# Will this change to a Trainium2 kernel pass its check?

The kernel runs 4 model parts in a row (eva02, gmlpl, whispd, pythia410) on the 8 cores of one Trainium2 chip. It is written with Tile and Bass and kept as a source tree under src/, which a build step joins into one file. The check builds it, runs it in the instruction-level simulator with the race detector on, and compares the outputs with a reference. The source before the change passes.

## The change

~~~diff
--- a/src/eva02/ffn.py
+++ b/src/eva02/ffn.py
@@ -23,12 +23,15 @@
     s.keep(hid, a.pairs[pair], p.silu[i % 2])
     s.keep(st, w.hid, w.hst)
     return hid, st
+def normalize(env, s, w, mv_ready):
+    wait(env.nc.vector, mv_ready)
+    for i in range(w.n):
+        t = s.dve(env.nc.vector.tensor_scalar(out=w.hid[:, i, :], in0=w.hid[:, i, :], scalar1=w.mv[:, i, 0:1], scalar2=w.mv[:, i, 1:2], op0=Alu.subtract, op1=Alu.mult))
+    s.keep(t, w.mv)
+    return t
 def norm_hidden(env, s, p, k, w, mv_ready, banks, free=None):
     nc, a = env.nc, env.arena
-    wait(nc.vector, mv_ready)
-    for i in range(w.n):
-        t = s.dve(nc.vector.tensor_scalar(out=w.hid[:, i, :], in0=w.hid[:, i, :], scalar1=w.mv[:, i, 0:1], scalar2=w.mv[:, i, 1:2], op0=Alu.subtract, op1=Alu.mult))
-    s.keep(t, w.mv)
+    t = normalize(env, s, w, mv_ready)
     wait(nc.tensor, t, free)
     ready = []
     for j in range(c.FFK):
--- /dev/null
+++ b/src/eva02/pieces.py
@@ -0,0 +1,36 @@
+from concourse.mybir import ActivationFunctionType as Act
+from src.common.section import wait
+from src.common.warm import BANK
+from src.eva02 import config as c
+class Pieces:
+    def __init__(self, env, p, k, w):
+        self.env, self.nc, self.p, self.k, self.w = env, env.nc, p, k, w
+    def down(self, fill):
+        for j in range(c.FFK):
+            fill.add(lambda s, j=j: self.turn_hidden(s, j))
+        for i in range(self.w.n):
+            for h in range(2):
+                fill.add(lambda s, i=i, h=h: self.down_half(s, i, h))
+    def turn_hidden(self, s, j):
+        nc, p, w = self.nc, self.p, self.w
+        ps = self.env.arena.bank16(BANK, w.n * 128, c.FFW)
+        for i in range(w.n):
+            tr = nc.tensor.transpose(ps[:, i * 128:(i + 1) * 128], w.hid[:, i, j * c.FFW:(j + 1) * c.FFW], self.k.ident[:])
+        t = s.pe(tr)
+        wait(nc.scalar, t)
+        u = s.act(nc.scalar.activation(out=w.hidt[:, j, :], in_=ps, func=Act.Identity, scale=p.cols2("g_hid", j), bias=p.cols2("b_hid", j)))
+        s.keep(t, w.hid, self.k.ident)
+        s.keep(u, w.hidt, p.cols2.cols)
+        return u
+    def down_half(self, s, i, h):
+        nc, p, w, cols = self.nc, self.p, self.w, slice(h * 512, (h + 1) * 512)
+        ps = self.env.arena.bank(BANK)
+        for j in range(c.FFK):
+            mm = nc.tensor.matmul(ps, lhsT=w.hidt[:, j, i * 128:(i + 1) * 128], rhs=p.wdown[:, j, cols], start=j == 0, stop=j == c.FFK - 1)
+        t = s.pe(mm)
+        wait(nc.scalar, t)
+        u = s.act(nc.scalar.copy(w.part[:, i, cols], ps))
+        s.keep(t, w.hidt, p.wdown)
+        s.keep(u, w.part)
+        return u
+
--- a/src/eva02/steps.py
+++ b/src/eva02/steps.py
@@ -49,8 +49,9 @@
             free = cols.turn(env, k.ident, s)
             s.keep(free, cols.cols, env.arena.pairs[3])
 def pieces(env, n):
-    with Section(env, "pieces") as s:
-        env.fill.put(s, n)
+    if n:
+        with Section(env, "pieces") as s:
+            env.fill.put(s, n)
 def attend(env, pipe, rounds=None):
     with Section(env, "eva_attend") as s:
         pipe.use(s)
@@ -91,6 +92,12 @@
         used = {}
         for i in slots:
             used[i] = ffn.down_slot(env, s, p, w, i, i % 2, ready, used.get(i - 2))
+def norm_hidden(env, k, p, wave):
+    w = p.w[wave]
+    with Section(env, f"eva_norm_{wave}") as s:
+        done, mv = shared_stats.collect(env, s, k, w.st_all, w.mv, w.n, 6, c.EPS)
+        s.keep(done, env.arena.pairs[3])
+        s.keep(ffn.normalize(env, s, w, mv), w.hid)
 def finish(env, k, p, wave, pair, idle=0):
     with Section(env, f"eva_out_{wave}") as s:
         warm(env, s, k, idle)
--- /dev/null
+++ b/src/gmlpl/pieces.py
@@ -0,0 +1,39 @@
+from concourse.mybir import AluOpType as Alu
+from src.common.section import wait
+from src.common.warm import BANK
+from src.gmlpl import config as c
+class Pieces:
+    def __init__(self, env, p, k, w):
+        self.env, self.nc, self.p, self.k, self.w = env, env.nc, p, k, w
+    def output(self, fill):
+        for m in range(c.CK):
+            fill.add(lambda s, m=m: self.mix(s, m))
+        for i in range(self.w.n):
+            for h in range(2):
+                fill.add(lambda s, i=i, h=h: self.partial(s, i, h))
+    def mix(self, s, m):
+        nc, p, w = self.nc, self.p, self.w
+        t0, t1, last = w.tokens.start, w.tokens.stop, w.tiles[-1]
+        ps = self.env.arena.bank(BANK, t1 - t0)
+        nc.tensor.matmul(ps, lhsT=self.k.ones[:], rhs=p.bpos[:, t0:t1], start=True, stop=False)
+        for j in range(last + 1):
+            lo = max(t0, j * 128)
+            mm = nc.tensor.matmul(ps[:, lo - t0:], lhsT=p.v[j][:, m * 128:(m + 1) * 128], rhs=p.wt[:, j, lo:t1], start=False, stop=j == last)
+        t = s.pe(mm)
+        wait(nc.vector, t, s.bank7)
+        u = s.dve(nc.vector.tensor_tensor(out=w.u[:, m, :], in0=ps, in1=w.u[:, m, :], op=Alu.mult))
+        s.keep(t, *p.v[:last + 1], p.wt, p.bpos, self.k.ones)
+        s.keep(u, w.u)
+        return u
+    def partial(self, s, i, h):
+        nc, p, w, cols = self.nc, self.p, self.w, slice(h * 384, (h + 1) * 384)
+        ps = self.env.arena.bank(BANK, 384)
+        for m in range(c.CK):
+            mm = nc.tensor.matmul(ps, lhsT=w.u[:, m, i * 128:(i + 1) * 128], rhs=p.wout[:, m, cols], start=m == 0, stop=m == c.CK - 1)
+        t = s.pe(mm)
+        wait(nc.scalar, t)
+        u = s.act(nc.scalar.copy(w.part[:, i, cols], ps))
+        s.keep(t, w.u, p.wout)
+        s.keep(u, w.part)
+        return u
+
--- a/src/gmlpl/steps.py
+++ b/src/gmlpl/steps.py
@@ -32,6 +32,12 @@
 def project_main(env, k, p, wave):
     with Section(env, f"gmlp_main_{wave}") as s:
         s.keep(project.main_half(env, s, p, p.w[wave], (2, 3, 4)), *env.arena.pairs[1:3])
+def norm_gate(env, k, p, wave):
+    w = p.w[wave]
+    with Section(env, f"gmlp_norm_{wave}") as s:
+        done, mv = shared_stats.collect(env, s, k, w.st_all, w.mv, w.n, 6, c.EPS)
+        s.keep(done, env.arena.pairs[3])
+        spatial.norm_gate(env, s, p, w, mv)
 def mix(env, k, p, wave, idle=0):
     w, pairs = p.w[wave], env.arena.pairs
     with Section(env, f"gmlp_mix_{wave}") as s:
--- a/src/pythia410/attention.py
+++ b/src/pythia410/attention.py
@@ -38,7 +38,7 @@
     wait(nc.vector, e)
     wait(nc.vector, s.dve(nc.vector.reciprocal(p.sum[:], p.sum[:])))
     u = s.dve(nc.vector.tensor_scalar(out=p.p[:], in0=p.p[:], scalar1=p.sum[:], scalar2=None, op0=Alu.mult))
-    warm(env, s, k, 12)
+    env.fill.put(s, 2) or warm(env, s, k, 12)
     pt, pn = env.arena.bank16(banks[1], n), env.arena.bank16(banks[2], n, 1)
     wait(nc.tensor, u)
     t0 = s.pe(nc.tensor.transpose(pt, p.p[:, 0:c.PAST], k.ident[:n, :n]))
--- a/src/pythia410/project.py
+++ b/src/pythia410/project.py
@@ -54,7 +54,7 @@
         mm = nc.tensor.matmul(ps, lhsT=p.ha[:, kt, :], rhs=p.wqkv[:, kt].rearrange("p a n -> p (a n)"), start=False, stop=kt == c.KT - 1)
     t = s.pe(mm)
     s.keep(t, p.ha, p.wqkv, p.bqkv, k.ones)
-    warm(env, s, k, 8)
+    env.fill.put(s, 2) or warm(env, s, k, 8)
     heads = ps[:, 0:256].rearrange("p (h e) -> p h e", h=4)
     out = p.qkv[:, 0:2, :].rearrange("p a (h e) -> p (a h) e", h=2)
     lo, hi = heads[:, :, 0:n], heads[:, :, n:2 * n]
--- a/src/pythia410/steps.py
+++ b/src/pythia410/steps.py
@@ -11,7 +11,7 @@
         warm(env, s, k, idle)
         t = p.cols.turn(env, k.ident, s)
         u = project.enter(env, s, p, k, y, 0)
-        warm(env, s, k, 16)
+        env.fill.put(s, 3) or warm(env, s, k, 16)
         prime(env, s, k, Act.Gelu_apprx_tanh)
         ha, hm = project.activations(env, s, p, k, (4, 6), u, t)
         got = project.qkv(env, s, p, k, 2, ha)
--- a/src/schedule.py
+++ b/src/schedule.py
@@ -9,10 +9,12 @@
 from src.eva02 import load as eload
 from src.eva02 import steps as eva
 from src.eva02.attention import Pipeline
+from src.eva02.pieces import Pieces as EvaPieces
 from src.eva02.plan import Plan as EvaPlan
 from src.gmlpl import config as gc
 from src.gmlpl import load as gload
 from src.gmlpl import steps as gmlp
+from src.gmlpl.pieces import Pieces as GmlpPieces
 from src.gmlpl.plan import Plan as GmlpPlan
 from src.pythia410 import cache as pcache
 from src.pythia410 import config as pc
@@ -95,18 +97,18 @@
     with meet(env, "a", w.mg[:]) as m:
         whisp.self_attend(env, k, w)
         m.gather(w.mix[:], STATS)
-    eva.pieces(env, 6)
-    assert not env.fill.left
-    with meet(env, "b", eb.land[:]) as m:
-        eva.down(env, k, e, "b", [0])
-        wload.output_weights(env, w, stream, "co")
-        eva.down(env, k, e, "b", [1, 2])
-        m.scatter(eb.part[:], a=16)
+    eva.pieces(env, len(env.fill.left))
+    wload.output_weights(env, w, stream, "co")
+    eva.norm_hidden(env, k, e, "b")
+    EvaPieces(env, e, k, eb).down(env.fill)
     with meet(env, "a", w.pays[:], env.y1[0:2]) as m:
         whisp.cross_attend(env, k, w)
         m.scatter(w.pay[:], "R (S a) n -> S a R n", a=wc.OWN)
         gmlp.finish(env, k, g, "a", ea.out, 1)
         m.gather(ga.out[:], TO_DRAM, a=16)
+    with meet(env, "b", eb.land[:]) as m:
+        eva.pieces(env, len(env.fill.left))
+        m.scatter(eb.part[:], a=16)
     gmlp.store(env, ga)
     with meet(env, "a", w.xn[:]) as m:
         whisp.join(env, k, w, idle=6)
@@ -131,24 +133,25 @@
     gmlp.project_main(env, k, g, "b")
     pythia.turn_keys(env, k, q, CHUNKS[:3])
     pload.keys(env, q, stream, CHUNKS[3:])
-    with meet(env, "b", gb.land[:]) as m:
-        gmlp.mix(env, k, g, "b")
-        gmlp.partials(env, k, g, "b")
-        m.scatter(gb.part[:], a=16)
+    gmlp.norm_gate(env, k, g, "b")
     pload.weights(env, q, stream)
     pload.values(env, q, stream)
     pcache.tables(env, q)
     pythia.turn_keys(env, k, q, CHUNKS[3:])
+    GmlpPieces(env, g, k, gb).output(env.fill)
     with meet(env, "a", q.land[:, 0, :]) as m:
         pythia.tokens(env, k, q, w.y)
         m.scatter(q.part[:], whisp.TO_OWNERS, a=pc.OWN)
-    with meet(env, "b", env.y1[2:4]) as m:
-        gmlp.finish(env, k, g, "b", eb.out, 1)
-        m.gather(gb.out[:], TO_DRAM, a=16)
+    with meet(env, "b", gb.land[:]) as m:
+        eva.pieces(env, len(env.fill.left))
+        m.scatter(gb.part[:], a=16)
     whisp.store(env, w)
     with meet(env, "a", q.y[:]) as m:
         pythia.finish(env, k, q, idle=8)
         m.gather(q.yown[:], whisp.TO_ALL)
+    with meet(env, "b", env.y1[2:4]) as m:
+        gmlp.finish(env, k, g, "b", eb.out, 1)
+        m.gather(gb.out[:], TO_DRAM, a=16)
     gmlp.store(env, gb)
     pythia.store(env, q)
 def run(tc, ins, outs):
--- a/src/whispd/cross_attention.py
+++ b/src/whispd/cross_attention.py
@@ -34,7 +34,11 @@
         for i in range(c.ST):
             mm = nc.tensor.matmul(out[:, h, :], lhsT=p.cpt[h % 2][:, i, :], rhs=p.cv[:, i, h * 64:(h + 1) * 64], start=i == 0, stop=i == c.ST - 1)
         valued.append(s.pe(mm))
-    scores(0), scores(1), turn(0), scores(2), values(0), turn(1), values(1), turn(2), values(2)
+    scores(0), scores(1)
+    env.fill.put(s, 2)
+    turn(0), scores(2), values(0), turn(1)
+    env.fill.put(s, 1)
+    values(1), turn(2), values(2)
     wait(nc.vector, expd)
     r = s.dve(nc.vector.reciprocal(p.sum[:], stats[:, 3:6]))
     wait(nc.vector, r, valued[-1])
--- a/src/whispd/steps.py
+++ b/src/whispd/steps.py
@@ -31,13 +31,14 @@
         ps = a.pair(0, 384, c.T)
         ticks = back(env, s, k, ps, c.T, p.mixt, p.wo, p.brow[0], [(k.ident[:c.T, :c.T], p.xb)], u)
         s.keep(ticks[-1], p.mixt, p.wo, p.brow[0], p.xb, k.ones)
-        warm(env, s, k, 9)
         t, low = norm_sum(env, s, p.ln[1], ps, ticks, p.hi, p.lo, p.xn)
+        env.fill.put(s, 3) or warm(env, s, k, 9)
         ready = turn(env, s, p, k, p.xn, p.ht, (4, 6), "g_c", "b_c", t)
         s.keep(ready, p.xn)
         prime(env, s, k, Act.Exp)
         qs = heads_t(env, s, p, p.q, p.wcq, p.ht, (2, 3), "b_cq", 0.125, ready=ready)
         s.keep(s.now("pe"), p.wcq, p.ht)
+        env.fill.put(s, 1)
         cross_attention.attend(env, s, p, k, [qs, low])
 def join(env, k, p, idle=0):
     a = env.arena
~~~

## Review

The diff moves the eva02 down projection and the gmlpl mix of wave b into fill pieces issued later, past the weight loads of other models. Which loads and steps now stand between the old and the new place of each moved piece?

~~~text
$ cat -n src/schedule.py | sed -n '82,160p'
82	    with meet(env, "b", eb.st_all[:]) as m:
83	        eva.gate(env, k, e, "b", [2])
84	        m.gather(eb.st_rows[:], STATS)
85	    with meet(env, "a", w.land[:, 0, :], ga.land[:]) as m:
86	        gmlp.mix(env, k, g, "a", idle=4)
87	        m.scatter(g.part3[:], whisp.TO_OWNERS, a=wc.OWN)
88	        gmlp.partials(env, k, g, "a")
89	        m.scatter(ga.part[:], a=16)
90	    with meet(env, "a", w.xb[:]) as m:
91	        whisp.enter_rows(env, k, w, g.bout, 0, idle=6)
92	        m.gather(w.y1[:], whisp.TO_ALL)
93	    eva.pieces(env, 2)
94	    wload.output_weights(env, w, stream, "o")
95	    with meet(env, "a", w.mg[:]) as m:
96	        whisp.self_attend(env, k, w)
97	        m.gather(w.mix[:], STATS)
98	    eva.pieces(env, 6)
99	    assert not env.fill.left
100	    with meet(env, "b", eb.land[:]) as m:
101	        eva.down(env, k, e, "b", [0])
102	        wload.output_weights(env, w, stream, "co")
103	        eva.down(env, k, e, "b", [1, 2])
104	        m.scatter(eb.part[:], a=16)
105	    with meet(env, "a", w.pays[:], env.y1[0:2]) as m:
106	        whisp.cross_attend(env, k, w)
107	        m.scatter(w.pay[:], "R (S a) n -> S a R n", a=wc.OWN)
108	        gmlp.finish(env, k, g, "a", ea.out, 1)
109	        m.gather(ga.out[:], TO_DRAM, a=16)
110	    gmlp.store(env, ga)
111	    with meet(env, "a", w.xn[:]) as m:
112	        whisp.join(env, k, w, idle=6)
113	        m.gather(w.xn2[:], whisp.TO_ALL)
114	    pcache.clear(env, q)
115	    with meet(env, "b", gb.rows[:], env.y0[2:5]) as m:
116	        eva.finish(env, k, e, "b", 1)
117	        gmlp.norm_rows(env, g, "b", eb.out)
118	        m.gather(gb.xn[:], SPREAD, a=16)
119	        m.gather(eb.out[:], TO_DRAM, a=16)
120	    pload.keys(env, q, stream, CHUNKS[:3], after=w.cmixt)
121	    with meet(env, "a", w.land[:, 0, :]) as m:
122	        whisp.feed_forward(env, k, w, idle=6)
123	        m.scatter(w.pd[:], whisp.TO_OWNERS, a=wc.OWN)
124	    eva.store(env, eb)
125	    with meet(env, "b", gb.st_all[:]) as m:
126	        gmlp.project_in(env, k, g, "b", main=False)
127	        m.gather(gb.st_rows[:], STATS)
128	    with meet(env, "a", w.y[:]) as m:
129	        whisp.finish(env, k, w, idle=6)
130	        m.gather(w.y2own[:], whisp.TO_ALL)
131	    gmlp.project_main(env, k, g, "b")
132	    pythia.turn_keys(env, k, q, CHUNKS[:3])
133	    pload.keys(env, q, stream, CHUNKS[3:])
134	    with meet(env, "b", gb.land[:]) as m:
135	        gmlp.mix(env, k, g, "b")
136	        gmlp.partials(env, k, g, "b")
137	        m.scatter(gb.part[:], a=16)
138	    pload.weights(env, q, stream)
139	    pload.values(env, q, stream)
140	    pcache.tables(env, q)
141	    pythia.turn_keys(env, k, q, CHUNKS[3:])
142	    with meet(env, "a", q.land[:, 0, :]) as m:
143	        pythia.tokens(env, k, q, w.y)
144	        m.scatter(q.part[:], whisp.TO_OWNERS, a=pc.OWN)
145	    with meet(env, "b", env.y1[2:4]) as m:
146	        gmlp.finish(env, k, g, "b", eb.out, 1)
147	        m.gather(gb.out[:], TO_DRAM, a=16)
148	    whisp.store(env, w)
149	    with meet(env, "a", q.y[:]) as m:
150	        pythia.finish(env, k, q, idle=8)
151	        m.gather(q.yown[:], whisp.TO_ALL)
152	    gmlp.store(env, gb)
153	    pythia.store(env, q)
154	def run(tc, ins, outs):
155	    env = Env(tc, ins, outs, ZONES)
156	    nc = env.nc
157	    env.y0 = nc.dram_tensor("y0_all", [ec.SLOTS, 128, ec.D], dt.bfloat16)
158	    env.y1 = nc.dram_tensor("y1_all", [gc.TILES, 128, gc.D], dt.bfloat16)
159	    with tc.manual_schedule(engines=ORDERED):
160	        k = Constants(env, env.arena["const"])
~~~

Lines 138-141 of src/schedule.py show pload.weights, pload.values and pcache.tables after the old mix of wave b; the changed mix comes after them. The new GmlpPieces read v, wt, bpos, wout and u of the gmlpl plan and write u and part. In which zones do these tiles lie, and in what order?

~~~text
$ cat -n src/gmlpl/plan.py | sed -n '1,75p'
1	from concourse import bass
2	from src.common.arena import BF16, F32
3	from src.common.columns import Columns
4	from src.common.norm import NormBuffers, STATS
5	from src.gmlpl import config as c
6	class Plan:
7	    def __init__(self, env, k):
8	        a, s = env.arena, env.src
9	        t = a["front"].take
10	        self.win = t("g_win", [128, c.KT, 2, c.CH])
11	        self.wout = t("g_wout", [128, c.CK, c.D])
12	        self.wpos = t("g_wpos", [128, c.TILES, c.TOKENS])
13	        self.wt = t("g_wt", [128, c.TILES, c.TOKENS])
14	        self.gs = t("g_gs", [128, c.CH])
15	        self.bs = t("g_bs", [128, c.CH])
16	        self.v = [t(f"g_v{i}", [128, c.CH]) for i in range(c.TILES)]
17	        t = a["link"].take
18	        self.bv = t("g_bv", [1, c.CH])
19	        self.bpos = t("g_bpos", [1, c.TOKENS])
20	        self.bout = t("g_bout", [1, c.D])
21	        me = env.rank_on(env.nc.sync)
22	        vec = [(n, s("gmlpl_" + n + "0"), 128) for n in ("g_a", "b_a")]
23	        vec += [("b_u", env.ins["gmlpl_b_in0"][bass.ds(me * c.CH, c.CH)], 128)]
24	        self.cols = Columns(env, a["link"], "g", 6, vec)
25	        for w in c.WAVES:
26	            a["wave_" + w].rewind()
27	        self.w = {w: Wave(env, a["wave_" + w], k, w) for w in c.WAVES}
28	        self.part3 = a["wave_a"].take("g_part3", [96, c.D])
29	class Wave:
30	    def __init__(self, env, zone, k, w):
31	        t, n = zone.take, len(c.WAVES[w])
32	        self.name, self.tiles, self.n = w, c.WAVES[w], n
33	        self.tokens = slice(self.tiles[0] * 128, self.tiles[-1] * 128 + 128)
34	        self.part = t(f"g_part_{w}", [128, n, c.D])
35	        self.xn = t(f"g_xn_{w}", [c.OWN, c.D])
36	        self.out = t(f"g_out_{w}", [c.OWN, c.D])
37	        self.ln = NormBuffers(zone, f"g_ln_{w}", c.OWN, c.D, k.power)
38	        self.rows = t(f"g_rows_{w}", [128, n, c.D])
39	        self.ht = t(f"g_ht_{w}", [128, c.KT, n * 128])
40	        self.land = t(f"g_land_{w}", [128, n, c.D])
41	        self.u = t(f"g_u_{w}", [128, c.CK, n * 128])
42	        self.vst = t(f"g_vst_{w}", [128, n, STATS], F32)
43	        self.st_rows = t(f"g_str_{w}", [n * STATS, 128], F32)
44	        self.st_all = t(f"g_sta_{w}", [n * STATS, 8, 128], F32)
45	        self.mv = t(f"g_mv_{w}", [128, n, 2], F32)
~~~

The gmlpl plan takes win, wout, wpos, wt, gs, bs and v in order from the zone front (lines 10-16); bpos lies in link, and u and part in the wave zones. The change puts pload.weights and pload.values before the moved mix. From which zones, with what rewinds, does the pythia plan of the diff's schedule take its weights and values?

~~~text
$ cat -n src/pythia410/plan.py | sed -n '1,60p'
1	from src.common.arena import BF16, F32
2	from src.common.columns import Columns
3	from src.common.norm import NormBuffers
4	from src.pythia410 import config as c
5	class Plan:
6	    def __init__(self, env, k):
7	        a, s = env.arena, env.src
8	        t = a["wave_b"].take
9	        self.kt = t("p_kt", [128, c.B, c.KEYS])
10	        self.kc = [t(f"p_kc{i}", [128, c.CHUNK, c.COLS]) for i in range(c.RING)]
11	        self.qd = a["wave_a"].take("p_qd", [128, c.B, 2 * c.B])
12	        a["front"].rewind()
13	        t = a["front"].take
14	        self.vc = t("p_vc", [128, c.B, c.COLS])
15	        self.wqkv = t("p_wqkv", [128, c.KT, 3, c.COLS])
16	        self.wo = t("p_wo", [128, c.D])
17	        self.wup = t("p_wup", [128, c.KT, c.FF])
18	        self.wdown = t("p_wdown", [128, c.FK, c.D])
19	        self.bqkv = t("p_bqkv", [1, 3, c.COLS])
20	        self.cs = t("p_cs", [c.B, 2, c.ROT])
21	        self.tab = t("p_tab", [c.B, 2, 4, c.ROT])
22	        self.hid = t("p_hid", [128, c.FK, c.B])
23	        self.ha = t("p_ha", [128, c.KT, c.B])
24	        self.hm = t("p_hm", [128, c.KT, c.B])
25	        self.ln = NormBuffers(a["front"], "p_ln", c.B, c.D, k.power)
26	        vec = [(n, s("pythia410_" + n), 128) for n in ("g_a", "b_a", "g_m", "b_m", "b_up")]
27	        self.cols = Columns(env, a["front"], "p", 6, vec)
28	        a["wave_a"].rewind()
29	        t = a["wave_a"].take
30	        self.brow = [t(f"p_brow{i}", [1, c.D]) for i in range(2)]
31	        self.x = t("p_x", [c.B, c.D])
32	        self.xn = t("p_xn", [c.B, c.D])
33	        self.rt = t("p_rt", [c.B, 4, 4, c.ROT], F32)
34	        self.qkv = t("p_qkv", [c.B, 3, c.COLS])
35	        self.vt = t("p_vt", [128, c.B])
36	        self.neg = t("p_neg", [2 * c.B, 1], F32)
37	        self.sum = t("p_sum", [2 * c.B, 1], F32)
38	        self.p = t("p_p", [2 * c.B, c.KEYS])
39	        self.pt = t("p_pt", [128, 2 * c.B])
40	        self.pn = t("p_pn", [1, 2 * c.B])
41	        self.new = t("p_new", [128, c.B], F32)
42	        self.mixt = t("p_mixt", [128, c.B])
43	        self.part = t("p_part", [c.B, c.D])
44	        self.land = t("p_land", [c.B, 1, c.D])
45	        self.yown = t("p_yown", [c.OWN, c.D])
46	        self.y = t("p_y", [c.B, c.D])
~~~

Lines 138-139 of src/schedule.py call pload.weights and pload.values. Which tiles does the pythia loader write in those two functions, and behind which waits?

~~~text
$ cat -n src/pythia410/load.py | sed -n '1,60p'
1	from src.pythia410 import config as c
2	def piece(env, name, tile, first, n):
3	    past = env.src(f"pythia410_{name}_past")
4	    return [(tile, tile[:, (0 if name == "k" else first):(n if name == "k" else first + n), h * c.HD:(h + 1) * c.HD], past[first:first + n, h].rearrange("b s e -> s b e")) for h in range(2)]
5	def keys(env, p, stream, chunks, after=None):
6	    stream.load(*[piece(env, "k", p.kc[i % c.RING], i * c.CHUNK, c.CHUNK) for i in chunks], after=after)
7	def values(env, p, stream, after=None):
8	    stream.load(*[piece(env, "v", p.vc, i, c.B // 2) for i in (0, c.B // 2)], after=after)
9	def weights(env, p, stream, after=None):
10	    s = env.src
11	    by_k = lambda n: s("pythia410_w_" + n).rearrange("(k p) n -> p k n", p=128)
12	    small = p.cols.loads() + [(p.cs, p.cs[:, i, :], env.ins["pythia410_" + n][0].partition_broadcast(c.B)) for i, n in enumerate(("cos", "sin"))]
13	    small += [(p.bqkv, p.bqkv[:, i, :], s("pythia410_b_" + n).unsqueeze(0)) for i, n in enumerate(("q", "k", "v"))]
14	    stream.load(
15	        small,
16	        [(p.wqkv, p.wqkv[:, :, i, :], by_k(n)) for i, n in enumerate(("q", "k", "v"))],
17	        [(p.wup, p.wup[:], by_k("up"))],
18	        [(p.wdown, p.wdown[:], by_k("down"))],
19	        [(p.wo, p.wo[:], s("pythia410_w_o"))],
20	        [(p.brow[i], p.brow[i][:], s("pythia410_b_" + n).unsqueeze(0)) for i, n in enumerate(("o", "down"))], after=after)
~~~

The pythia plan rewinds front at line 12 and takes vc, wqkv, wo, wup and wdown from its start; src/pythia410/load.py lines 7-20 load them through stream.load with after=None. What does rewind mean in src/common/arena.py, the import of both plans, and what does a take over live bytes do about the earlier readers?

~~~text
$ grep -rnE '^' src/common/arena.py
1:from concourse import mybir
2:BF16, F32, U8 = mybir.dt.bfloat16, mybir.dt.float32, mybir.dt.uint8
3:WIDTH = {BF16: 2, F32: 4, U8: 1}
4:BASE = 16512
5:TOP = 229312
6:HOME = (0, 0, 1, 1, 2, 2, 3, 4)
7:class Zone:
8:    def __init__(self, nc, name, start, end):
9:        self.nc, self.name, self.start, self.end, self.at, self.high = nc, name, start, end, start, start
10:    def take(self, name, shape, dtype=BF16):
11:        size = WIDTH[dtype]
12:        for n in shape[1:]:
13:            size *= n
14:        size = (size + 31) // 32 * 32
15:        assert self.at + size <= self.end, f"zone {self.name}: {name} needs {size} bytes, {self.end - self.at} left"
16:        tensor = self.nc.alloc_sbuf_tensor_at(name, list(shape), dtype, offset=self.at)
17:        self.at += size
18:        self.high = max(self.high, self.at)
19:        return tensor
20:    def rewind(self, to=None):
21:        self.at = self.start if to is None else to
22:class Arena:
23:    def __init__(self, nc, zones):
24:        self.nc = nc
25:        assert nc.sbuf_base <= BASE
26:        self.slab = nc.alloc_sbuf_tensor("arena", [128, TOP - nc.sbuf_base], U8)
27:        at, self.zones = BASE, {}
28:        for name, size in zones:
29:            self.zones[name] = Zone(nc, name, at, at + size)
30:            at += size
31:        assert at <= TOP, f"zones reach {at - TOP} bytes past the end"
32:        self.pairs = [nc.alloc_psum_tensor(f"banks{i}", [128, 1 + (i < 3), 512], F32) for i in range(5)]
33:    def __getitem__(self, name):
34:        return self.zones[name]
35:    def span(self, name, first, last):
36:        self.zones[name] = Zone(self.nc, name, self.zones[first].start, self.zones[last].end)
37:        return self.zones[name]
38:    def homes(self, banks):
39:        return [self.pairs[i] for i in sorted({HOME[b] for b in banks})]
40:    def bank(self, i, n=512, rows=128):
(45 lines in all)
~~~

The pythia plan rewinds front at line 12 of src/pythia410/plan.py, so its tiles may lie on gmlpl tiles whose last reads the change moves later. Which constants in src give the sizes of these tiles, and where are stream.load, keep and the fill queue defined?

~~~text
$ grep -rnE '^[A-Z][A-Z0-9_, ]* = |ZONES|^class Stream|    def (load|keep|put|add|pe|act|dve|use)\b|^from|rewind|KB|def (meet|mix|partials)\b' src
src/gmlpl/config.py:1:ALL8 = ("core_a", "core_b", "hbm")
src/gmlpl/config.py:2:D = 768
src/gmlpl/config.py:3:KT = D // 128
src/gmlpl/config.py:4:CH = 384
src/gmlpl/config.py:5:CK = CH // 128
src/gmlpl/config.py:6:INNER = 3072
src/gmlpl/config.py:7:TILES = 4
src/gmlpl/config.py:8:TOKENS = 128 * TILES
src/gmlpl/config.py:9:EPS = 1e-5
src/gmlpl/config.py:10:WAVES = {"a": (0, 1), "b": (2, 3)}
src/gmlpl/config.py:11:OWN = 32
src/gmlpl/config.py:12:SHARDS = {"gmlpl_g_s0": (ALL8,), "gmlpl_b_s0": (ALL8,), "gmlpl_w_out0": (ALL8, None)}
src/gmlpl/output.py:1:from src.common.own import sum_rows
src/gmlpl/output.py:2:from src.common.section import wait
src/gmlpl/output.py:3:from src.gmlpl import config as c
src/gmlpl/project.py:1:from concourse.mybir import AluOpType as Alu
src/gmlpl/project.py:2:from concourse.mybir import ActivationFunctionType as Act
src/gmlpl/project.py:3:from src.common.section import wait
src/gmlpl/project.py:4:from src.gmlpl import config as c
src/gmlpl/plan.py:1:from concourse import bass
src/gmlpl/plan.py:2:from src.common.arena import BF16, F32
src/gmlpl/plan.py:3:from src.common.columns import Columns
src/gmlpl/plan.py:4:from src.common.norm import NormBuffers, STATS
src/gmlpl/plan.py:5:from src.gmlpl import config as c
src/gmlpl/plan.py:26:            a["wave_" + w].rewind()
src/gmlpl/steps.py:1:from concourse.mybir import ActivationFunctionType as Act
src/gmlpl/steps.py:2:from src.common import shared_stats
src/gmlpl/steps.py:3:from src.common.rows import turn_slots
src/gmlpl/steps.py:4:from src.common.section import Section
src/gmlpl/steps.py:5:from src.common.warm import prime, warm
src/gmlpl/steps.py:6:from src.gmlpl import config as c
src/gmlpl/steps.py:7:from src.gmlpl import enter, output, project, spatial
src/gmlpl/steps.py:35:def mix(env, k, p, wave, idle=0):
src/gmlpl/steps.py:48:def partials(env, k, p, wave):
src/gmlpl/enter.py:1:from src.common.norm import row_apply, row_stats
src/gmlpl/enter.py:2:from src.gmlpl import config as c
src/gmlpl/load.py:1:from concourse import bass
src/gmlpl/load.py:2:from src.gmlpl import config as c
src/gmlpl/spatial.py:1:from concourse.mybir import AluOpType as Alu
src/gmlpl/spatial.py:2:from src.common.section import wait
(313 lines in all)
~~~

The arena hands out fixed offsets and a rewind moves the cursor alone (lines 10-21 of src/common/arena.py); gmlpl sizes follow from D 768, KT 6, CH 384, CK 3, TILES 4, TOKENS 512. The 40 lines cut off the rest, among them stream.load, keep and fill. Where else is zone front taken or spanned, in what plan order, and which constants size the pythia tiles?

~~~text
$ grep -rnE '\["?front|span\(|"front"|ZONES|front\.|(B|COLS|KT|FF|FK|ROT|PAST|KEYS|OWN|CHUNK|RING|HD) = .*|Plan\(env' src
src/gmlpl/config.py:3:KT = D // 128
src/gmlpl/config.py:11:OWN = 32
src/gmlpl/plan.py:9:        t = a["front"].take
src/schedule.py:28:ZONES = (("const", 1792), ("front", 43520), ("main", 22528), ("wave_a", 33856), ("wave_b", 44288), ("side", 58496), ("link", 8192))
src/schedule.py:155:    env = Env(tc, ins, outs, ZONES)
src/schedule.py:162:        e, g, w = EvaPlan(env, k), GmlpPlan(env, k), WhispPlan(env, k)
src/schedule.py:163:        q = PythiaPlan(env, k)
src/common/arena.py:35:    def span(self, name, first, last):
src/common/stream.py:1:RING = 12
src/whispd/config.py:4:KT = D // 128
src/whispd/config.py:7:OWN = 12
src/whispd/config.py:9:HD = 64
src/whispd/config.py:10:COLS = HEADS * HD
src/whispd/config.py:14:FF = 384
src/whispd/config.py:15:FK = FF // 128
src/pythia410/config.py:3:KT = D // 128
src/pythia410/config.py:4:B = 48
src/pythia410/config.py:5:OWN = 6
src/pythia410/config.py:6:HD = 64
src/pythia410/config.py:7:COLS = 128
src/pythia410/config.py:8:PAST = 128
src/pythia410/config.py:9:KEYS = PAST + 1
src/pythia410/config.py:10:FF = 512
src/pythia410/config.py:11:FK = FF // 128
src/pythia410/config.py:12:ROT = 8
src/pythia410/config.py:14:CHUNK = 8
src/pythia410/config.py:15:RING = 3
src/pythia410/plan.py:12:        a["front"].rewind()
src/pythia410/plan.py:13:        t = a["front"].take
src/pythia410/plan.py:25:        self.ln = NormBuffers(a["front"], "p_ln", c.B, c.D, k.power)
src/pythia410/plan.py:27:        self.cols = Columns(env, a["front"], "p", 6, vec)
src/eva02/config.py:5:KT = D // 128
src/eva02/config.py:7:HD = 64
src/eva02/config.py:8:COLS = HEADS * HD
src/eva02/config.py:9:FF = 336
src/eva02/plan.py:8:        t = a["front"].take
src/eva02/plan.py:16:        self.ln1 = [NormBuffers(a["front"], f"e_ln1_{i}", 128, c.D, k.power) for i in range(c.SLOTS)]
src/eva02/plan.py:17:        a["front"].rewind()
src/eva02/steps.py:12:        tabs = front.Tables(env, s, p, k)
src/eva02/steps.py:14:        normed = front.norm(env, s, p, {1: tabs.expand, 2: tabs.columns})
(47 lines in all)
~~~

Pythia B is 48 and COLS 128, so vc spans 48*128*2 = 12288 bytes from the front start; gmlpl wout follows win, 6*2*384*2 = 9216, if gmlpl also starts there. Zone front has 43520 bytes, and src/eva02/plan.py rewinds it at line 17. How do the pieces' Section and keep order a later load against reads of the same bytes?

~~~text
$ cat -n src/common/section.py | sed -n '1,80p'
1	from collections import namedtuple
2	Tick = namedtuple("Tick", "line n")
3	class Line:
4	    def __init__(self, tc, name, step=1):
5	        self.sem, self.step, self.n = tc.alloc_semaphore(name), step, 0
6	    def mark(self, inst):
7	        inst.then_inc(self.sem, self.step)
8	        self.n += self.step
9	        return Tick(self, self.n)
10	    @property
11	    def now(self):
12	        return Tick(self, self.n)
13	def flat(ticks):
14	    for t in ticks:
15	        if isinstance(t, (list, tuple)) and not isinstance(t, Tick):
16	            yield from flat(t)
17	        elif t is not None:
18	            yield t
19	def wait(engine, *ticks):
20	    top = {}
21	    for t in flat(ticks):
22	        if t.n > top.get(t.line, 0):
23	            top[t.line] = t.n
24	    for line, n in top.items():
25	        engine.wait_ge(line.sem, n)
26	class Section:
27	    def __init__(self, env, name):
28	        self.env, self.name, self.done = env, name, {}
29	        self.lines, self.kept, self.bank7 = env.lines, {}, None
30	    def __enter__(self):
31	        for line in self.lines.values():
32	            line.n = 0
33	        self.guard = self.env.tc.tile_critical(name=self.name, done=self.done)
34	        self.guard.__enter__()
35	        return self
36	    def __exit__(self, *error):
37	        if error[0] is None:
38	            for (_, line), (tensor, n) in self.kept.items():
39	                self.done.setdefault((line.sem, n), []).append(tensor[:])
40	            for line in self.lines.values():
41	                if line.n:
42	                    self.done.setdefault((line.sem, line.n), [])
43	        return self.guard.__exit__(*error)
44	    def pe(self, inst):
45	        return self.lines["pe"].mark(inst)
46	    def act(self, inst):
47	        return self.lines["act"].mark(inst)
48	    def dve(self, inst):
49	        return self.lines["dve"].mark(inst)
50	    def pool(self, inst):
51	        return self.lines["pool"].mark(inst)
52	    def now(self, name):
53	        return self.lines[name].now
54	    def keep(self, ticks, *tensors):
55	        for tick in flat([ticks]):
56	            for tensor in tensors:
57	                key = tensor.name, tick.line
58	                if tick.n > self.kept.get(key, (None, 0))[1]:
59	                    self.kept[key] = tensor, tick.n
~~~

Section opens tile_critical and hands the kept tensors and ticks to it at exit (lines 30-43). Line 162 of src/schedule.py builds EvaPlan before GmlpPlan, and src/eva02/plan.py rewinds front at line 17. Does anything there move the front cursor after that rewind, and where do hid, part and hst of the eva wave lie?

~~~text
$ cat -n src/eva02/plan.py | sed -n '1,60p'
1	from src.common.arena import BF16, F32
2	from src.common.columns import Columns
3	from src.common.norm import NormBuffers, STATS
4	from src.eva02 import config as c
5	class Plan:
6	    def __init__(self, env, k):
7	        a, s = env.arena, env.src
8	        t = a["front"].take
9	        self.x = [t(f"e_x{i}", [128, c.D]) for i in range(c.SLOTS)]
10	        self.xn = [t(f"e_xn{i}", [128, c.D]) for i in range(c.SLOTS)]
11	        self.ht = t("e_ht", [128, c.KT, c.TOKENS])
12	        self.wk, self.wq, self.wv = (t(f"e_w{n}", [128, c.KT, c.COLS]) for n in "kqv")
13	        self.cs = t("e_cs", [128, 2, c.SLOTS, 32])
14	        self.csx = t("e_csx", [128, 2, c.SLOTS, 128])
15	        self.raw = t("e_rawk", [128, c.TOKENS])
16	        self.ln1 = [NormBuffers(a["front"], f"e_ln1_{i}", 128, c.D, k.power) for i in range(c.SLOTS)]
17	        a["front"].rewind()
18	        self.wgu = t("e_wgu", [128, c.KT, 2, c.FF])
19	        self.wdown = t("e_wdown", [c.FFW, c.FFK, c.D])
20	        t = a["main"].take
21	        self.brow = [None, t("e_brow1", [1, c.D])]
22	        self.bgu = t("e_bgu", [1, 2, c.FF])
23	        self.silu = [t(f"e_silu{i}", [128, c.FF]) for i in range(2)]
24	        vec = [(n, s("eva02_" + n), 128) for n in ("g_m", "b_m")] + [(n, s("eva02_" + n), c.FFW) for n in ("g_hid", "b_hid")]
25	        self.cols2 = Columns(env, a["main"], "e2", 6, vec)
26	        env.main_free = a["main"].at
27	        self.brow[0] = t("e_brow0", [1, c.D])
28	        self.cos = t("e_cos", [128, c.TOKENS])
29	        self.sin = t("e_sin", [128, c.TOKENS])
30	        self.rot = t("e_rot", [128, 128])
31	        self.turnsin = [t("e_turnsin0", [128, c.TOKENS]), t("e_turnsin1", [128, 384])]
32	        self.bq8 = t("e_bq8", [128, 1], F32)
33	        self.kk = t("e_kk", [128, c.TOKENS])
34	        self.v = t("e_v", [128, c.SLOTS, c.COLS])
35	        self.neg = [t(f"e_neg{i}", [128, 1], F32) for i in range(2)]
36	        self.sum = [t(f"e_sum{i}", [128, 1], F32) for i in range(2)]
37	        self.p = [t(f"e_p{i}", [128, c.TOKENS]) for i in range(2)]
38	        self.pt = [t(f"e_pt{i}", [128, c.TOKENS]) for i in range(2)]
39	        self.wo = t("e_wo", [128, c.D])
40	        self.w = {w: Wave(env, a["wave_" + w], k, w) for w in c.WAVES}
41	        self.cols = Columns(env, a["main"], "e", 2, [(n, s("eva02_" + n), 128) for n in ("g_a", "b_a", "b_q", "b_k", "b_v")])
42	class Wave:
43	    def __init__(self, env, zone, k, w):
44	        t, n, own = zone.take, len(c.WAVES[w]), c.own_rows(w)
45	        self.name, self.slots, self.own, self.n = w, c.WAVES[w], own, n
46	        self.land = t(f"e_land_{w}", [128, n, c.D])
47	        self.rows = t(f"e_rows_{w}", [128, n, c.D])
48	        self.ht = t(f"e_ht2_{w}", [128, c.KT, n * 128])
49	        self.part = t(f"e_part_{w}", [128, n, c.D])
50	        self.raw = t(f"e_raw_{w}", [128, n * 128])
51	        self.q = t(f"e_q_{w}", [128, n * 128])
52	        self.mixt = t(f"e_mixt_{w}", [128, n * 128])
53	        self.xo = t(f"e_xo_{w}", [own, c.D])
54	        self.x1 = t(f"e_x1_{w}", [own, c.D], F32)
55	        self.xn = t(f"e_xn2_{w}", [own, c.D])
56	        self.ln = NormBuffers(zone, f"e_ln2_{w}", own, c.D, k.power)
57	        self.hid = t(f"e_hid_{w}", [128, n, c.FF])
58	        self.hst = t(f"e_hst_{w}", [128, n, STATS], F32)
59	        self.st_rows = t(f"e_str_{w}", [n * STATS, 128], F32)
60	        self.st_all = t(f"e_sta_{w}", [n * STATS, 8, 128], F32)
~~~

The rewind puts the cursor of front back to its start: wgu and wdown (lines 18-19) precede the gmlpl tiles in front, so gmlpl win starts past them, and the arithmetic must include them. Zone wave_b holds hid, part and hst. Does lib/concourse track accesses by overlapping bytes, and what does the simulator or Tile do with a read through a tensor whose bytes another tensor overwrote?

~~~text
$ grep -rnE 'uninit|unwritten|stale|owner|overlap|not written|clobber' lib/concourse
(library or docs, not printed)
~~~

The grep lists an interval overlap test and a call from instruction to accessed tiles in lib/concourse/tile_rust.pyi, lines 941 and 1110; it did not show what a foreign read does. The weight loads run through stream.load with after=None. Does src/common/stream.py hold a load back for readers that come later in program order, and does it tell Tile of the bytes it writes?

~~~text
$ cat -n src/common/stream.py | sed -n '1,60p'
1	RING = 12
2	class Stream:
3	    def __init__(self, env, ring=RING):
4	        self.env = env
5	        self.sems = [env.tc.alloc_semaphore(f"load_{i}") for i in range(ring)]
6	        self.next = 0
7	        self.queues = {"sp": env.nc.sync, "act": env.nc.scalar}
8	    def load(self, *groups, queue="sp", after=None):
9	        issue = self.queues[queue]
10	        done = {}
11	        with self.env.tc.tile_critical(name="load", done=done):
12	            if after is not None:
13	                issue.keepalive_nop([issue.lower_ap(after[:])])
14	            for group in groups:
15	                sem = self.sems[self.next % len(self.sems)]
16	                self.next += 1
17	                count = 0
18	                for _, out, src in group:
19	                    issue.dma_start(out=out, in_=src).then_inc(sem, 16)
20	                    count += 16
21	                done[(sem, count)] = list({id(t): t[:] for t, _, _ in group}.values())
22	                if after is not None:
23	                    done[(sem, count)].append(after[:])
24	                    after = None
~~~

Lines 8-24 of src/common/stream.py issue the DMAs inside a tile_critical named load, in program order, and declare the written tiles at done; with after=None no line there holds them for a later reader. What do the docs say about Tile's ordering between tensors that share bytes, and about a read whose bytes another tensor now holds?

~~~text
$ grep -rnE 'another tensor|other tensor|different tensor|alloc_sbuf_tensor_at|last wrote|overwritten|race detector|uninitiali[sz]ed|same address|alias' docs
(library or docs, not printed)
~~~

The docs answer the question on order: docs/trainium-docs/programming-models/02-tile.md line 154 says, for sections with done=, that tensors which alloc_sbuf_tensor_at put on shared bytes under different names count as aliases, and that Tile orders their accesses outside a section's body and at the body's edges. No printed line showed how the simulator reports a foreign read. Eva D and pythia D of 1024 are likely, not printed. Will the check reject the moved mix and partial because front already holds pythia weights?

## Verdict

1. The change moves wave b's gmlpl mix and partials from src/schedule.py lines 134-137 to fill pieces that come after pload.weights and pload.values (lines 138-139). These pieces read v, wt and wout.
2. Front is shared. src/eva02/plan.py lines 17-19 rewind it and take wgu and wdown: with likely D 1024, 8*2*336*2 + 3*1024*2 = 16896 bytes. src/gmlpl/plan.py lines 10-16 go on: win 9216, wout 26112-30720, wpos to 34816, wt to 38912, gs and bs to 40448, v to 43520, the zone's size in line 28 of src/schedule.py.
3. src/pythia410/plan.py lines 12-18 rewind to the start: vc 12288, wqkv to 18432, wo to 20480, wup to 28672, wdown to 36864 (likely D 1024). wup and wdown together cover wout; wdown covers the start of wt.
4. Before, program order put mix and partials ahead of these loads. Now src/common/stream.py lines 8-24 issue them first; after=None gives no hold for later readers.
5. Tile orders such aliases outside section bodies and at the edges of bodies, so a race is less likely than an ordered read of foreign bytes; Section passes the kept tensors (lines 30-43). No line reloads wout or wt between load and pieces in the printed schedule.
6. Largest risk, and it likely fires: partial reads wout after wup and wdown own its bytes. Whether the simulator names this a bad read or wrong values was not printed.
7. Open: the fill's bank7 waits, PSUM sharing and eva piece order were not read.

Forecast: bad read.

## The check

~~~text
tile_stack_eva02_gmlpl_whispd_pythia410.py: 50 modules, 2430 lines
E   concourse.bass_interp.WorkerFailure: Worker process crashed during simulation: 3 (exit code 1), 4 (exit code 1), 5 (exit code 1), 6 (exit code 1), 7 (exit code 1), 8 (exit code 1)
E   Worker 3 raised RuntimeError: Attempt to read data for sbuf tensor timed_kernel/g_wt_212 (id: 114) accessed memory that's potentially conflicting with
E     - timed_kernel/p_wdown_323 (debug: Some(OpDebugInfo(OpDebugInfoData { op_name: None, tensorizer_id: None, filename: Some("tile_stack_eva02_gmlpl_whispd_pythia410.py"), lineno: Some(103), bass_funcname: Some("common_arena__Zone.take"), kernel_name: Some("test_tile_stack_eva02_gmlpl_whispd_pythia410:timed_kernel"), 
E    [len(self.mem_ids) = 251]
E   caused by RuntimeError: in instruction I-3209: OpDebugInfo(OpDebugInfoData { op_name: None, tensorizer_id: None, filename: Some("tile_stack_eva02_gmlpl_whispd_pythia410.py"), lineno: Some(664), bass_funcname: Some("gmlpl_pieces__Pieces.mix"), kernel_name: Some("test_tile_stack_eva02_gmlpl_whispd_pythia410:timed_kernel"), 
E   (The other workers' errors are in this exception's `raised`, and on stderr.)
1 failed
~~~

## Finding the cause

The check raised on a read of g_wt in gmlpl Pieces.mix, whose bytes p_wdown had last written; the question of foreign bytes stands for wout too. One possible cure is room outside front for the late gmlpl tiles or for the early pythia weights. Which zones does WhispPlan (line 162 of src/schedule.py) hold?

~~~text
$ cat -n src/whispd/plan.py | sed -n '1,75p'
1	from src.common.arena import BF16, F32
2	from src.common.columns import Columns
3	from src.common.norm import NormBuffers
4	from src.whispd import config as c
5	class Plan:
6	    def __init__(self, env, k):
7	        a, s = env.arena, env.src
8	        t = a["side"].take
9	        self.wckv = t("w_wckv", [128, c.KT, 2, c.COLS])
10	        self.wqkv = t("w_wqkv", [128, c.KT, 3, c.COLS])
11	        self.wcq = t("w_wcq", [128, c.KT, c.COLS])
12	        self.wup = t("w_wup", [128, c.KT, c.FF])
13	        self.wdown = t("w_wdown", [128, c.FK, c.D])
14	        self.ckt = [t(f"w_ckt{g}", [n, c.SRC]) for g, (_, n) in enumerate(c.GROUPS)]
15	        self.cv = t("w_cv", [128, c.ST, c.COLS])
16	        self.bv = t("w_bv", [1, 2, c.COLS])
17	        self.brow = [t(f"w_brow{i}", [1, c.D]) for i in range(3)]
18	        self.mask = t("w_mask", [c.T, c.T])
19	        self.pay = t("w_pay", [c.T, c.PAY], F32)
20	        at = a["side"].at
21	        self.pd = t("w_pd", [c.T, c.D])
22	        self.y2own = t("w_y2own", [c.OWN, c.D])
23	        a["side"].rewind(at)
24	        self.hi = t("w_hi", [c.T, c.D])
25	        self.lo = t("w_lo", [c.T, c.D])
26	        at = a["side"].at
27	        self.mem = t("w_mem", [128, c.ST, c.D])
28	        self.memt = t("w_memt", [128, c.KT, c.SRC])
29	        end = a["side"].at
30	        a["side"].rewind(at)
31	        self.wo = t("w_wo", [128, c.KT, c.D])
32	        self.wco = t("w_wco", [128, c.KT, c.D])
33	        assert a["side"].at == end
34	        self.hid = t("w_hid", [128, c.FK, c.T])
35	        self.land = t("w_land", [c.T, 1, c.D])
36	        vec = [(n, s("whispd_" + n), 128) for n in ("g_a", "b_a", "g_c", "b_c", "g_m", "b_m", "b_up")]
37	        for n in ("b_q", "b_k", "b_cq", "b_ck"):
38	            vec += [(f"{n}{g}", env.ins["whispd_" + n][x:x + m], m) for g, (x, m) in enumerate(c.GROUPS)]
39	        self.cols = Columns(env, a["side"], "w", 6, vec)
40	        self.tokens(env, k)
41	    def tokens(self, env, k):
42	        zone = env.arena["main"]
43	        zone.rewind(env.main_free)
44	        t = zone.take
45	        at = zone.at
46	        self.mix = t("w_mix", [c.HALF, c.COLS])
47	        zone.rewind(at)
48	        self.pays = t("w_pays", [c.OWN, 8, c.PAY], F32)
49	        zone.rewind(at)
50	        self.x0 = t("w_x0", [c.OWN, c.D])
51	        self.y1 = t("w_y1", [c.OWN, c.D])
52	        self.xn2 = t("w_xn2", [c.OWN, c.D])
53	        at = zone.at
54	        self.y = t("w_y", [c.T, c.D])
55	        zone.rewind(at)
56	        self.xb = t("w_xb", [c.T, c.D])
57	        self.xn = t("w_xn", [c.T, c.D])
58	        self.ln = [NormBuffers(zone, f"w_ln{i}", n, c.D, k.power) for i, n in enumerate((c.T, c.T, c.OWN))]
59	        self.ht = t("w_ht", [128, c.KT, c.T])
60	        self.q = [t(f"w_q{g}", [n, c.T]) for g, (_, n) in enumerate(c.GROUPS)]
61	        self.kt = [t(f"w_kt{g}", [n, c.T]) for g, (_, n) in enumerate(c.GROUPS)]
62	        self.v = t("w_v", [c.T, c.COLS])
63	        self.neg = t("w_neg", [c.T, c.HEADS], F32)
64	        self.sum = t("w_sum", [c.T, c.HEADS], F32)
65	        self.p = t("w_p", [c.HALF, c.HEADS, c.T])
66	        self.pt = t("w_pt", [c.T, c.HEADS, c.HALF])
67	        self.mixt = t("w_mixt", [128, c.KT, c.T])
68	        self.cmixt = t("w_cmixt", [128, c.KT, c.OWN])
69	        self.oh = t("w_oh", [c.OWN, c.D])
70	        self.ol = t("w_ol", [c.OWN, c.D])
71	        self.fm = t("w_fm", [c.OWN, 4, 24], F32)
72	        zone = env.arena["wave_a"]
73	        t, start = zone.take, zone.at
74	        self.mg = t("w_mg", [c.HALF, 8, c.COLS])
75	        zone.rewind(start)
~~~

src/whispd/plan.py lines 8-39 put the whispd weights in side; wckv, wqkv, wcq, wup and wdown come first, and lines 42-71 put tokens in main. Pythia wup, wdown and the tiles after them could lie on these bytes once whispd has finished. Who else takes side, and which values of D, HEADS, SRC and GROUPS set the sizes?

~~~text
$ grep -rnE '"side"|^D = |^D, |^HEADS|^SRC|^GROUPS|^FFW|^FFK|^T = |^ST = |^D=' src
src/gmlpl/config.py:2:D = 768
src/schedule.py:30:ZONES = (("const", 1792), ("front", 43520), ("main", 22528), ("wave_a", 33856), ("wave_b", 44288), ("side", 58496), ("link", 8192))
src/common/env.py:5:GROUPS = [list(range(CORES))]
src/whispd/config.py:2:HEADS4 = ("core_b", "hbm")
src/whispd/config.py:3:D = 768
src/whispd/config.py:5:T = 96
src/whispd/config.py:8:HEADS = 3
src/whispd/config.py:11:GROUPS = ((0, 128), (128, 64))
src/whispd/config.py:12:SRC = 768
src/whispd/config.py:13:ST = SRC // 128
src/whispd/plan.py:8:        t = a["side"].take
src/whispd/plan.py:20:        at = a["side"].at
src/whispd/plan.py:23:        a["side"].rewind(at)
src/whispd/plan.py:26:        at = a["side"].at
src/whispd/plan.py:29:        end = a["side"].at
src/whispd/plan.py:30:        a["side"].rewind(at)
src/whispd/plan.py:33:        assert a["side"].at == end
src/whispd/plan.py:39:        self.cols = Columns(env, a["side"], "w", 6, vec)
src/pythia410/config.py:2:D = 1024
src/build.py:13:SRC = Path(__file__).resolve().parent
src/eva02/config.py:4:D = 1024
src/eva02/config.py:6:HEADS = 2
src/eva02/config.py:10:FFK, FFW = 3, 112
~~~

WhispPlan alone of the printed plans takes side; eva02 and pythia D are 1024, so the front offsets worked out in the review hold, and KT 6 with COLS 192 puts whispd wckv, wqkv and wcq in side's first 13824 bytes. The diff's pythia plan also builds Columns and NormBuffers in front. Does src/common/columns.py write its tiles at build, or at the load and turn alone?

~~~text
$ cat -n src/common/columns.py | sed -n '1,50p'
1	from src.common.arena import BF16, F32
2	from src.common.section import wait
3	class Columns:
4	    def __init__(self, env, zone, prefix, bank, vectors):
5	        self.first, n, self.widths = {}, 0, {}
6	        for name, ap, width in vectors:
7	            self.first[name], self.widths[name] = n, width
8	            n += ap.shape[0] // width
9	        assert n <= 128
10	        self.rows = zone.take(f"{prefix}_rows", [n, 128], BF16)
11	        self.cols = zone.take(f"{prefix}_cols", [128, n], F32)
12	        self.n, self.bank, self.vectors = n, bank, vectors
13	    def clear(self, env):
14	        env.nc.vector.memset(self.rows[:], 0.0)
15	    def loads(self):
16	        out = []
17	        for name, ap, width in self.vectors:
18	            k, at = ap.shape[0] // width, self.first[name]
19	            out.append((self.rows, self.rows[at:at + k, :width], ap.rearrange("(k w) -> k w", w=width)))
20	        return out
21	    def load(self, env):
22	        if any(v[2] < 128 for v in self.vectors):
23	            self.clear(env)
24	        for _, out, src in self.loads():
25	            env.nc.sync.dma_start(out=out, in_=src)
26	    def turn(self, env, ident, s=None):
27	        nc = env.nc
28	        ps = env.arena.bank16(self.bank, self.n)
29	        tr = nc.tensor.transpose(ps, self.rows[:], ident[:self.n, :self.n])
30	        if s is None:
31	            nc.vector.tensor_copy(self.cols[:], ps)
32	            return None
33	        t = s.pe(tr)
34	        s.keep(t, ident)
35	        wait(nc.vector, t)
36	        t = s.dve(nc.vector.tensor_copy(self.cols[:], ps))
37	        s.keep(t, self.rows)
38	        return t
39	    def block(self, name, n):
40	        return self.cols[:, self.first[name]:self.first[name] + n]
41	    def __call__(self, name, j=0, rows=None):
42	        at = self.first[name] + j
43	        return self.cols[:rows or self.widths[name], at:at + 1]
~~~

After the whispd projection weights, wup and wdown reach up to 23040 in side. The diff edits the whispd steps. Do finish and store in src/whispd/steps.py, the latter at line 148 of src/schedule.py before the change, still read tiles of side?

~~~text
$ cat -n src/whispd/steps.py | sed -n '38,100p'
38	        prime(env, s, k, Act.Exp)
39	        qs = heads_t(env, s, p, p.q, p.wcq, p.ht, (2, 3), "b_cq", 0.125, ready=ready)
40	        s.keep(s.now("pe"), p.wcq, p.ht)
41	        env.fill.put(s, 1)
42	        cross_attention.attend(env, s, p, k, [qs, low])
43	def join(env, k, p, idle=0):
44	    a = env.arena
45	    with Section(env, "whisp_join") as s:
46	        warm(env, s, k, idle)
47	        warm(env, s, k, 9)
48	        prime(env, s, k, Act.Exp)
49	        t = cross_attention.join(env, s, p)
50	        u = cross_attention.turn_mix(env, s, p, k, 4, t)
51	        ps = a.pair(0, 384, c.OWN)
52	        mine = k.own[c.OWN][:]
53	        ticks = back(env, s, k, ps, c.OWN, p.cmixt, p.wco, p.brow[1], [(mine, p.hi), (mine, p.lo)], u)
54	        s.keep(ticks[-1], p.cmixt, p.wco, p.brow[1], p.hi, p.lo, k.own[c.OWN], k.ones)
55	        warm(env, s, k, 9)
56	        t, low = norm_sum(env, s, p.ln[2], ps, ticks, p.oh, p.ol, p.xn2)
57	        s.keep(t, p.xn2)
58	        s.keep(low, a.pairs[0])
59	def feed_forward(env, k, p, idle=0):
60	    with Section(env, "whisp_ffn") as s:
61	        warm(env, s, k, idle)
62	        ready = turn(env, s, p, k, p.xn, p.ht, (4, 6), "g_m", "b_m", None)
63	        s.keep(s.now("pe"), p.xn)
64	        prime(env, s, k, Act.Gelu_apprx_tanh)
65	        hid = ffn.up(env, s, p, (0, 1, 2), ready)
66	        warm(env, s, k, 2)
67	        ffn.down_partial(env, s, p, 2, hid, ready)
68	        s.keep(hid, env.arena.pairs[0], env.arena.pairs[1])
69	def finish(env, k, p, idle=0):
70	    nc, a = env.nc, env.arena
71	    with Section(env, "whisp_out") as s:
72	        warm(env, s, k, idle)
73	        ps = a.pair(0, 384, c.OWN)
74	        eye = k.ident[:c.OWN, :c.OWN]
75	        ticks = sum_rows(env, s, k, ps, p.land, c.OWN, 1, c.OWN, bias=p.brow[2][:], residual=[(eye, p.oh), (eye, p.ol)])
76	        s.keep(ticks[-1], p.land, p.oh, p.ol, p.brow[2], k.picks[c.OWN][0], k.ident, k.ones)
77	        wait(nc.vector, ticks[0])
78	        x = s.dve(nc.vector.tensor_copy(p.y2own[:, 0:384], ps[:, 0, :]))
79	        wait(nc.scalar, ticks[1])
80	        y = s.act(nc.scalar.copy(p.y2own[:, 384:768], ps[:, 1, :]))
81	        s.keep([x, y], p.y2own, a.pairs[0])
82	def store(env, p):
83	    env.nc.sync.dma_start(out=env.outs[2][:, :], in_=p.y[:])
~~~

Columns writes rows in clear and through the DMAs of its loads, and cols in turn, and nothing at build; whispd finish reads land, oh, ol and brow[2], and store reads y, so side's first 23040 bytes are free after feed_forward. In the diff gmlpl Pieces.mix waits on s.bank7, a question left open in the review. Who sets bank7?

~~~text
$ grep -rnE 'bank7|class Fill|\.fill\b|self\.left|BANK\b|bank\(7|bank16\(7' src
src/gmlpl/pieces.py:3:from src.common.warm import BANK
src/gmlpl/pieces.py:17:        ps = self.env.arena.bank(BANK, t1 - t0)
src/gmlpl/pieces.py:23:        wait(nc.vector, t, s.bank7)
src/gmlpl/pieces.py:30:        ps = self.env.arena.bank(BANK, 384)
src/schedule.py:45:    Source(env, w, k, env.fill)
src/schedule.py:100:    eva.pieces(env, len(env.fill.left))
src/schedule.py:103:    EvaPieces(env, e, k, eb).down(env.fill)
src/schedule.py:110:        eva.pieces(env, len(env.fill.left))
src/schedule.py:141:    GmlpPieces(env, g, k, gb).output(env.fill)
src/schedule.py:146:        eva.pieces(env, len(env.fill.left))
src/schedule.py:164:        stream, env.fill = Stream(env), Fill(env)
src/common/warm.py:2:BANK = 7
src/common/warm.py:7:    wait(env.nc.tensor, s.bank7)
src/common/warm.py:9:        mm = env.nc.tensor.matmul(env.arena.bank(BANK), lhsT=k.ident[:], rhs=from_ident, start=True, stop=True)
src/common/warm.py:11:    s.keep(t, k.ident, *env.arena.homes([BANK]))
src/common/warm.py:15:class Fill:
src/common/warm.py:17:        self.env, self.left = env, []
src/common/warm.py:19:        self.left.append(work)
src/common/warm.py:21:        found = bool(self.left)
src/common/warm.py:22:        for _ in range(min(n, len(self.left))):
src/common/warm.py:23:            wait(self.env.nc.tensor, s.bank7)
src/common/warm.py:24:            t = self.left.pop(0)(s)
src/common/warm.py:25:            s.bank7 = [s.bank7, t]
src/common/warm.py:26:            s.keep(t, *self.env.arena.homes([BANK]))
src/common/section.py:29:        self.lines, self.kept, self.bank7 = env.lines, {}, None
src/common/exchange.py:8:        self.cc, self.left = cc, list(zip(dsts, cc.sems))
src/common/exchange.py:10:        dst, sem = self.left.pop(0)
src/whispd/source.py:3:from src.common.warm import BANK
src/whispd/source.py:17:        ps = self.env.arena.bank16(BANK, c.SRC)
src/whispd/source.py:28:        ps, cols = self.env.arena.bank(BANK, 384, m), slice(h * 384, (h + 1) * 384)
src/whispd/source.py:39:        ps = self.env.arena.bank(BANK, c.COLS)
src/whispd/steps.py:35:        env.fill.put(s, 3) or warm(env, s, k, 9)
src/whispd/steps.py:41:        env.fill.put(s, 1)
src/whispd/cross_attention.py:38:    env.fill.put(s, 2)
src/whispd/cross_attention.py:40:    env.fill.put(s, 1)
src/pythia410/project.py:57:    env.fill.put(s, 2) or warm(env, s, k, 8)
src/pythia410/steps.py:14:        env.fill.put(s, 3) or warm(env, s, k, 16)
src/pythia410/attention.py:41:    env.fill.put(s, 2) or warm(env, s, k, 12)
src/eva02/front.py:146:    return s.act(nc.scalar.copy(p.v[:, 4, :], a.bank(7, 128)))
src/eva02/steps.py:54:            env.fill.put(s, n)
(45 lines in all)
~~~

pcache.clear stands at line 114 of src/schedule.py, long before whispd ends. If clear writes a pythia tile that moves to side, it would strike live whispd weights. Which tiles do clear and tables in src/pythia410/cache.py write?

~~~text
$ cat -n src/pythia410/cache.py | sed -n '1,50p'
1	from concourse.mybir import AluOpType as Alu
2	from src.common.section import wait
3	from src.pythia410 import config as c
4	def turn_keys(env, s, p, k, chunks, banks, free=None):
5	    nc = env.nc
6	    done = []
7	    for n, i in enumerate(chunks):
8	        kc = p.kc[i % c.RING]
9	        ps = env.arena.bank16(banks[n % len(banks)], c.CHUNK * 128).rearrange("p (b s) -> p b s", b=c.CHUNK)
10	        wait(nc.tensor, free if n < len(banks) else done[n - len(banks)])
11	        for b in range(c.CHUNK):
12	            tr = nc.tensor.transpose(ps[:, b, :], kc[:, b, :], k.ident[:])
13	        t = s.pe(tr)
14	        s.keep(t, kc, k.ident)
15	        dst = p.kt[:, i * c.CHUNK:(i + 1) * c.CHUNK, 0:c.PAST]
16	        if n % 2:
17	            wait(nc.scalar, t)
18	            done.append(s.act(nc.scalar.copy(dst, ps)))
19	        else:
20	            wait(nc.vector, t)
21	            done.append(s.dve(nc.vector.tensor_copy(dst, ps)))
22	    s.keep(done, p.kt, *env.arena.homes(banks))
23	    return done
24	def clear(env, p):
25	    env.nc.vector.memset(p.qd[:], 0.0)
26	def tables(env, p):
27	    nc, n = env.nc, c.ROT
28	    both = [c.B, 2, 2, n]
29	    nc.gpsimd.tensor_scalar(out=p.tab[:, :, 0:2, :], in0=p.cs[:].unsqueeze(2).to_broadcast(both), scalar1=0.125, scalar2=None, op0=Alu.mult)
30	    nc.gpsimd.tensor_copy(p.tab[:, :, 2:4, :], p.cs[:].unsqueeze(2).to_broadcast(both))
~~~

src/pythia410/cache.py line 25 writes qd and lines 29-30 write tab, so clear touches no tile that would move. src/common/warm.py lines 22-26 answer the bank7 question: put waits for the earlier pieces and collects each new tick. With wup, wdown and the small pythia tiles moved to side over finished whispd weights, do the late gmlpl reads find their own bytes?

The message names a read of g_wt in Pieces.mix of src/gmlpl/pieces.py that met bytes of p_wdown. In front, gmlpl follows eva02 wgu and wdown, 10752 + 6144 = 16896 bytes, so wout lies at 26112-30720, wt at 34816-38912 and v at 40448-43520. Pythia restarts front at 0: wup lies at 20480-28672 and wdown at 28672-36864, over wout and the start of wt; bqkv, cs, tab, hid and ha follow over wt. The change removed mix and partials of wave b from before pload.weights and pload.values in src/schedule.py and queued them by GmlpPieces(env, g, k, gb).output(env.fill) after those loads.

~~~diff
--- a/src/pythia410/plan.py
+++ b/src/pythia410/plan.py
@@ -14,6 +14,8 @@
         self.vc = t("p_vc", [128, c.B, c.COLS])
         self.wqkv = t("p_wqkv", [128, c.KT, 3, c.COLS])
         self.wo = t("p_wo", [128, c.D])
+        a["side"].rewind()
+        t = a["side"].take
         self.wup = t("p_wup", [128, c.KT, c.FF])
         self.wdown = t("p_wdown", [128, c.FK, c.D])
         self.bqkv = t("p_bqkv", [1, 3, c.COLS])
~~~

The kernel likely passes: front then ends below 26112, because ln and cols take at most 43520 - 39712 = 3808 bytes after 20480, and side holds 16384 + 2848 = 19232 bytes over whispd weights ending at 23040.

~~~text
tile_stack_eva02_gmlpl_whispd_pythia410.py: 50 modules, 2432 lines
Relative error of output 0 in the simulator: 5.332e-03
Relative error of output 1 in the simulator: 6.440e-03
Relative error of output 2 in the simulator: 7.941e-03
Relative error of output 3 in the simulator: 8.376e-03
1 passed
~~~

## Why

In src/schedule.py the change queues wave b's gmlpl mix and partials after pload.weights. The gmlpl and pythia plans share zone front: wt of src/gmlpl/plan.py lies at 34816-38912 from its start, and wdown of src/pythia410/plan.py, taken after the rewind, at 28672-36864. The changed run raised in Pieces.mix on a read of g_wt, naming p_wdown as potentially conflicting. The patch took wup, wdown and the tiles through hm from side, leaving ln and cols lower in front, and that run passed. The runs do not isolate the share of each moved tile; the overlap of wup and wdown with wout was computed, but no printed message named it.

In this kernel, reading wt before the loads that reuse its bytes held, reading it after them failed, and reading it after loads placed on other bytes held.

Read before the verdict: src/schedule.py:82-160, src/gmlpl/plan.py:1-75, src/pythia410/plan.py:1-60, src/pythia410/load.py:1-60, src/common/section.py:1-80, src/eva02/plan.py:1-60, src/common/stream.py:1-60.
